# Will this change to a Trainium2 kernel pass its check?

The kernel runs 3 model parts in a row (pe, gru, lumina) on the 8 cores of one Trainium2 chip. It is written with Tile and Bass and kept as a source tree under src/, which a build step joins into one file. The check builds it, runs it in the instruction-level simulator with the race detector on, and compares the outputs with a reference. The source before the change passes.

## The change

~~~diff
--- a/src/common/arena.py
+++ b/src/common/arena.py
@@ -12,8 +12,6 @@
         self.used = used
     def __getitem__(self, name):
         self.used.add(name)
-        return super().__getitem__(name)
-    def read(self, name):
         return super().__getitem__(name)
 class Arena:
     def __init__(self, nc):
--- a/src/gru/load.py
+++ b/src/gru/load.py
@@ -26,5 +26,5 @@
         k["gb_ol"].append(stream.load(sp, t["gb_ol"][32 * g : 32 * g + 32, :], ins["gru_b_o"][at : at + c.OUT_W].partition_broadcast(32)))
     return k
 def last_rows(nc, t, stream):
-    return [stream.load(nc.sync, t["gxl"][32 * g : 32 * g + 32, :], t.read("y_g")[64:96, c.OUT_W * (g % 2) : c.OUT_W * (g % 2) + c.OUT_W]) for g in range(4)]
+    return [stream.load(nc.sync, t["gxl"][32 * g : 32 * g + 32, :], t["y_g"][64:96, c.OUT_W * (g % 2) : c.OUT_W * (g % 2) + c.OUT_W]) for g in range(4)]
 
--- a/src/gru/out.py
+++ b/src/gru/out.py
@@ -25,7 +25,8 @@
     v = nc.vector
     for ticket in tk["gb_o"] + tk["gb_ol"] + tk["gxl"]:
         stream.need(v, ticket)
-    s.rs.up(v.tensor_tensor(out=t["gyp"][:, :], in0=t.read("y_g")[0:64, 0:768], in1=t["gb_o"][:, :], op=ALU.add))
+    s.y0.wait(v, 1)
+    s.rs.up(v.tensor_tensor(out=t["gyp"][:, :], in0=t["y_g"][0:64, 0:768], in1=t["gb_o"][:, :], op=ALU.add))
     s.rs.up(v.tensor_tensor(out=t["gxl"][:, :], in0=t["gxl"][:, :], in1=t["gb_ol"][:, :], op=ALU.add))
 def add_early(nc, a, t, s):
     s.rs.wait(nc.vector, 1)
--- a/src/gru/section.py
+++ b/src/gru/section.py
@@ -8,19 +8,21 @@
 FREES = (5, 11, 17, 19)
 def section(tc, a, t, k, ins, stream, tk, every):
     nc = tc.nc
-    s = Sems(tc, "g", own="ho fin", pe="pb pt pr pz pn pe pl dn fm ht bt", act="r z n hl da kp", dve="dv h t1 t2 zh om on hm yp yl fy y st fi fo hr rs",
+    s = Sems(tc, "g", own="ho fin", pe="pb pt pr pz pn pe pl dn fm ht bt yr", act="r z n hl da kp y0", dve="y1 dv h t1 t2 zh om on hm yp yl fy y st fi fo hr rs",
              pool="rv rp")
     done = {}
     a.used.clear()
     with tc.tile_critical(name="gru", done=done):
-        tk["gxl"] = load.last_rows(nc, t, stream)
         e = iter(range(mlp.M))
         for b in range(3):
             drive.all_rows(nc, a, t, s, stream, tk, b)
         drive.first_state(nc, a, t, k, s, stream, tk)
         for b in range(3, 6):
             drive.all_rows(nc, a, t, s, stream, tk, b)
-        down_e(nc, a, t, s, e, 5)
+        s.da.wait(nc.tensor, 2)
+        s.dv.wait(nc.tensor, 3)
+        mlp.turn_back(nc, a, t, k, s)
+        down_e(nc, a, t, s, e, 3)
         for gate in (0, 2, 1):
             drive.share(nc, a, t, s, stream, tk, 0, gate)
         for step in range(c.STEPS):
@@ -39,18 +41,10 @@
             recur.turn_state(nc, a, t, k, s, step, "on")
             down_e(nc, a, t, s, e, 2 if step + 1 < c.STEPS else 0)
         out.last(nc, a, t, s)
-        tk |= {"lw_o": [], "lw_gu": []}
-        for part in range(3):
-            s.dn.wait(nc.sync, part + 1)
-            tk["lw_o"] += l_load.w_o(nc, t, ins, stream, part)
-            if part < 2:
-                s.hm.wait(nc.sync, 2 * part + 3)
-                tk["lw_gu"].append(l_load.gate_up(nc, t, ins, stream, part))
-        s.dn.wait(nc.sync, 4)
-        tk |= l_load.rows(nc, t, every, stream)
         recur.store_rest(nc, a, t, s, 0)
         for b in (1, 3, 5):
             drive.store_all(nc, a, t, s, b)
+        mlp.store_rows(nc, a, t, s, 0)
         for step in range(c.STEPS):
             if step:
                 recur.keep(nc, t, s, step)
@@ -62,6 +56,19 @@
         recur.store_main(nc, a, t, s, 0)
         for b in (0, 2, 4):
             drive.store_all(nc, a, t, s, b)
+        mlp.store_rows(nc, a, t, s, 1)
+        s.y0.wait(nc.sync, 1)
+        s.y1.wait(nc.sync, 1)
+        tk["gxl"] = load.last_rows(nc, t, stream)
+        tk |= {"lw_o": [], "lw_gu": []}
+        for part in range(3):
+            s.dn.wait(nc.sync, part + 1)
+            tk["lw_o"] += l_load.w_o(nc, t, ins, stream, part)
+            if part < 2:
+                s.hm.wait(nc.sync, 2 * part + 3)
+                tk["lw_gu"].append(l_load.gate_up(nc, t, ins, stream, part))
+        s.dn.wait(nc.sync, 4)
+        tk |= l_load.rows(nc, t, every, stream)
         for step in range(c.STEPS):
             recur.products(nc, a, t, s, step)
             recur.store_main(nc, a, t, s, step + 1)
--- a/src/pe/front.py
+++ b/src/pe/front.py
@@ -7,19 +7,19 @@
 def names(op, *numbers):
     return " ".join(f"{op}{n}" for n in numbers)
 LAST = attention.PER * len(attention.BLOCKS)
-PE = """H14 T0 H8 T1 H5 c0 H3 T2 B K0 c1 T3 Q0 c2 T4 x0 V0 c3 T5 c4 T6 K1 c5 T7 T8 y0 K2 T9 x1 V1 k0 q0
+PE = """H6 A H8 T0 H8 T1 H5 c0 H3 T2 B K0 c1 T3 Q0 c2 T4 x0 V0 c3 T5 c4 T6 K1 c5 T7 T8 y0 K2 T9 x1 V1 k0 q0
         K3 x2 V2a x3 V2b k1 k2 s0 Q1a V3a s1 s2 w0 Q1b k3 s3 w1 V3b y1 q1 s4 w2 V4 w3 s5 w4 s6 w5 Q2a s7 s8 w6 Q2b
         s9 w7 y2 s10 w8 q2 s11 w9
         """ + " ".join(f"s{n + 2} w{n}" for n in range(10, LAST - 2)) + f" w{LAST - 2} w{LAST - 1}"
 ACT = "T0 T1 c0 W T2 B K0 c1 T3 Q0 c2 T4 V0 c3 T5 c4 T6 K1 c5 T7 T8 K2 T9 V1 K3 V2 e0 e1 e2 Q1 e3 V3 e4 V4 e5 e6 e7 Q2 " + names("e", *range(8, LAST))
-DVE = """S0 G0 N0 S1 G1 S2 N1 G2 A W N2 S3 G3 S4 N3 G4 S5 x0 N4 G5 S6 X0 N5 G6 S7 N6 G7 S8 N7 G8 S9 N8 G9 y0 x1 N9
+DVE = """S0 G0 A N0 S1 G1 S2 N1 G2 W N2 S3 G3 S4 N3 G4 S5 x0 N4 G5 S6 X0 N5 G6 S7 N6 G7 S8 N7 G8 S9 N8 G9 y0 x1 N9
          Y0 X1 x2 k0 x3 X2 q0 X3 Z0 k1 k2 k3 y1 q1 Y1 Z1 d0 y2 Y2 Z2 q2 d1 d2 d3 d4"""
 POOL = "R0 R1 D0 R2 D1 R3 D2 R4 D3 R5 D4 R6 D5 R7 R8 R9"
 TURNS = Turns(pe=PE, act=ACT, dve=DVE)
 UNIT = {"K": 0, "Q": 1, "k": 0, "q": 1, "x": 0, "y": 1, "X": 0, "Y": 1}
 def section(tc, a, t, k, ins, stream):
     nc, tk = tc.nc, {}
-    s = Sems(tc, "pf", own="ws fg fin", pe="bm tr ct pj rt nr pv st2 po fl qt", act="be ht cs qb vv ex ln qs",
+    s = Sems(tc, "pf", own="ws fg fin", pe="gt bm tr ct pj rt nr pv st2 po fl qt", act="be ht cs qb vv ex ln qs",
              dve="vec st ag hr t1 qc ro sq nk kb bd cl fm rc nd", pool="ve rs cd bz")
     def pe(order):
         for op, i, part in steps(order):
@@ -30,6 +30,8 @@
                 ln_a.transpose(nc, a, t, k, s, i)
             elif op == "B":
                 ln_a.biases(nc, a, t, s, stream, tk)
+            elif op == "A":
+                ln_a.turn_vectors(nc, a, t, s, stream, tk)
             elif op == "H":
                 warm(nc, a, t, i, 7)
             elif op in "xy":
@@ -70,7 +72,7 @@
             elif op == "N":
                 ln_a.normalize(nc, t, s, i)
             elif op == "A":
-                ln_a.gain(nc, t, s, stream, tk)
+                ln_a.gain(nc, a, t, s)
             elif op == "W":
                 ln_a.scale_weights(nc, t, s, stream, tk, nc.vector, range(4, 8))
             elif op in "xy":
@@ -95,11 +97,11 @@
     with tc.tile_critical(name="pe_front", done=done):
         tk.update(l_load.cond(nc, t, ins, stream))
         tk.update(load.first(nc, t, ins, stream))
-        load.tables(nc, t, ins, stream, tk, nc.gpsimd, 0)
+        for j in range(2):
+            load.tables(nc, t, ins, stream, tk, nc.gpsimd, j)
         pe("H6 M")
         mod.silu(nc, a, t, s)
         nc.scalar.preload_act_table_set("natural_log_exp_and_others")
-        load.tables(nc, t, ins, stream, tk, nc.scalar, 1)
         tk.update(load.second(nc, t, s, ins, stream, tk))
         tk.update(l_load.modulation(nc, t, ins, stream))
         s.bz.up(nc.gpsimd.memset(t["bvrow"][:, :], 0.0))
--- a/src/pe/ln_a.py
+++ b/src/pe/ln_a.py
@@ -3,14 +3,22 @@
 from src.pe import config as c
 AF = mybir.ActivationFunctionType
 ALU = mybir.AluOpType
-def gain(nc, t, s, stream, tk):
-    stream.need(nc.vector, tk["gb"][0])
-    s.vec.up(nc.vector.tensor_copy(t["gain"][:, :], t["gb_a"][:, 0, :]))
+def turn_vectors(nc, a, t, s, stream, tk):
+    for j, ticket in enumerate(tk["gb"]):
+        stream.need(nc.tensor, ticket)
+        for ch in range(c.K):
+            last = nc.tensor.matmul(a.bank(5, 1, at=8 * j + ch), lhsT=t["gb_row"][:, j, ch :: c.K], rhs=t["ones"][0:1, 0:1], start=True, stop=True, skip_group_check=True)
+    s.gt.up(last)
+def gain(nc, a, t, s):
+    s.gt.wait(nc.vector, 1)
+    nc.vector.tensor_copy(t["gain"][:, :], a.bank(5, 8))
+    s.vec.up(nc.vector.tensor_copy(t["gb_a"][:, :], a.bank(5, 8, at=8)))
 def biases(nc, a, t, s, stream, tk):
     pe = nc.tensor
-    for ticket in [tk["gb"][1]] + tk["w"] + tk["b"]:
+    for ticket in tk["w"] + tk["b"]:
         stream.need(pe, ticket)
-    b_a, one = t["gb_a"][:, 1, :], t["ones"][0:1, 0:1]
+    s.vec.wait(pe, 1)
+    b_a, one = t["gb_a"], t["ones"][0:1, 0:1]
     for m in range(2):
         for ch in range(c.K):
             pe.matmul(a.bank(6, 1, at=m), lhsT=t["wraw"][:, m, ch, :], rhs=b_a[:, ch : ch + 1], start=ch == 0, stop=False)
--- a/src/pe/load.py
+++ b/src/pe/load.py
@@ -11,7 +11,7 @@
         k["x", i] = stream.load(sp, t["x"][:, i, :], x[:, i, :])
         for m, name in weights.get(i, ()):
             k["w"].append(stream.load(sp, t["wraw"][:, m, :, :], ins[name].rearrange("(p j) n -> p j n", j=8)))
-    k["gb"] = [stream.load(act, t["gb_a"][:, j, :], ins[name].rearrange("(p j) -> p j", j=8)) for j, name in enumerate(("pe_g_a", "pe_b_a"))]
+    k["gb"] = [stream.load(act, t["gb_row"][:, j, :], ins[name][:].partition_broadcast(1)) for j, name in enumerate(("pe_g_a", "pe_b_a"))]
     k["b"] = [stream.load(act, t["braw"][:, j, :], ins[name][:].partition_broadcast(1)) for j, name in enumerate(("pe_b_q", "pe_b_k", "pe_b_v"))]
     return k
 def own_rows(nc, t, ins):
--- a/src/pe/mlp.py
+++ b/src/pe/mlp.py
@@ -35,16 +35,20 @@
     s.dn.wait(nc.vector, i + 1)
     s.xm.wait(nc.vector, 2)
     s.yt.up(nc.vector.scalar_tensor_tensor(t["gxT"][:, ch, :], g_part(a, i), t["vec"][:, 48 + ch : 49 + ch], t["xT"][:, ch, :], ALU.mult, ALU.add))
-def turn_back(nc, a, t, k, s, which):
-    s.ge.wait(nc.tensor, M)
-    for i in which:
-        ch = CHUNKS[i]
-        s.yt.wait(nc.tensor, i + 1)
-        last = nc.tensor.transpose(a.bank_bf(4, 128, rows=slice(0, 96), at=128 * ch), t["gxT"][:, ch, :], k.ident)
-    s.yr.up(last)
-def store_rows(nc, a, t, s):
-    s.yr.wait(nc.scalar, s.yr.count())
-    s.y.up(nc.scalar.copy(t["y_g"][:, :], a.bank_bf(4, 1024, rows=slice(0, 96))))
+ROW_BANKS = (5, 7)
+def turn_back(nc, a, t, k, s):
+    for ch in range(8):
+        last = nc.tensor.transpose(a.bank_bf(ROW_BANKS[ch // 4], 128, rows=slice(0, 96), at=128 * (ch % 4)), t["gxT"][:, ch, :], k.ident)
+        if ch % 4 == 3:
+            s.yr.up(last)
+def store_rows(nc, a, t, s, half):
+    eng = nc.vector if half else nc.scalar
+    s.yr.wait(eng, half + 1)
+    out, ps = t["y_g"][:, 512 * half : 512 * half + 512], a.bank_bf(ROW_BANKS[half], 512, rows=slice(0, 96))
+    if half:
+        s.y1.up(eng.tensor_copy(out, ps))
+    else:
+        s.y0.up(eng.copy(out, ps))
 def down_e(nc, a, t, i):
     for n in range(2):
         last = nc.tensor.matmul(a.bank(6, rows=slice(64 * n, 64 * n + 64)), lhsT=t["hid"][:, i, 96:160], rhs=t["w_down"][:, i, 512 * n : 512 * n + 512], start=i == 0, stop=False, skip_group_check=True)
--- a/src/pe/mlp_section.py
+++ b/src/pe/mlp_section.py
@@ -6,7 +6,7 @@
 from src.pe import ln_m, mlp
 def section(tc, a, t, k, ins, stream, tk, every):
     nc = tc.nc
-    s = Sems(tc, "pm", own="ge yt y fin", pe="mt gt lt lp up dn yr", pool="ld", dve="mc lf lw lc se gm xm lq ls lb lf2")
+    s = Sems(tc, "pm", own="ge yt fin", pe="mt gt lt lp up dn", pool="ld", dve="mc lf lw lc se gm xm lq ls lb lf2")
     done = {}
     a.used.clear()
     with tc.tile_critical(name="pe_mlp", done=done):
@@ -31,10 +31,8 @@
         s.lc.wait(nc.tensor, 1)
         for i in range(8):
             mlp.down_g(nc, a, t, s, stream, tk, i)
-        mlp.turn_back(nc, a, t, k, s, range(8))
         for m in range(mlp.M):
             mlp.gelu(nc, a, t, s, m)
-        mlp.store_rows(nc, a, t, s)
         tables.duplicate(nc, t, s, stream, tk)
         s.gm.up(nc.vector.memset(t["gh0"][:, :], 0.0))
         ln_m.residual(nc, a, t, s)
@@ -47,5 +45,5 @@
         for i in range(8):
             fold.projections(nc, t, s, stream, tk, range(3 * i, 3 * i + 3) if i < 2 else range(i + 4, i + 5))
             mlp.finish_g(nc, a, t, s, i)
-        close(nc, a, s, done, "dve act pe pool", [(s.ge, ["hid"]), (s.yt, ["gxT", 0, 1]), (s.y, ["y_g", 2])], [every])
+        close(nc, a, s, done, "dve act pe pool", [(s.ge, ["hid", 2]), (s.yt, ["gxT", 0, 1])], [every])
 
--- a/src/pe/out.py
+++ b/src/pe/out.py
@@ -2,14 +2,11 @@
 from src.pe import config as c
 def buffers(nc):
     return nc.dram_tensor("y0_g", [c.ROWS - c.FIRST, c.D], BF), nc.dram_tensor("y0_e", [c.FIRST, c.D], BF)
-def sends_g(t, buf):
-    place = lambda rank: buf[:, :].rearrange("(t r i) f -> r t i f", t=6, r=8)[rank]
-    return [(place, t["y_g"][:, :])]
-def sends_e(t, buf):
-    place = lambda rank: buf[:, :].rearrange("(r m) (n f) -> r n m f", r=8, n=2)[rank]
-    return [(place, t["y_e"][:, :])]
-def store_g(nc, bufs, out, here):
-    return nc.sync.dma_start(out=out[c.FIRST :, :], in_=bufs[0][:, :], cond=here)
-def store_e(nc, bufs, out, here):
-    return nc.sync.dma_start(out=out[0 : c.FIRST, :], in_=bufs[1][:, :], cond=here)
+def sends(t, bufs):
+    g = lambda rank: bufs[0][:, :].rearrange("(t r i) f -> r t i f", t=6, r=8)[rank]
+    e = lambda rank: bufs[1][:, :].rearrange("(r m) (n f) -> r n m f", r=8, n=2)[rank]
+    return [(g, t["y_g"][:, :]), (e, t["y_e"][:, :])]
+def store(nc, bufs, out, here):
+    return (nc.sync.dma_start(out=out[c.FIRST :, :], in_=bufs[0][:, :], cond=here),
+            nc.sync.dma_start(out=out[0 : c.FIRST, :], in_=bufs[1][:, :], cond=here))
 
--- a/src/pe/plan.py
+++ b/src/pe/plan.py
@@ -16,7 +16,8 @@
     "vec": ("D", 3136, (128, 64), F32),
     "lbd": ("D", 3776, (128, 8), F32),
     "gain": ("D", 3328, (128, 8), F32),
-    "gb_a": ("D", 3424, (128, 2, 8), BF),
+    "gb_a": ("D", 3424, (128, 8), BF),
+    "gb_row": ("D", 34816, (1, 2, 1024), BF),
     "mv": ("D", 3456, (128, 16, 2), F32),
     "rs": ("D", 3584, (128, 16), F32),
     "beff": ("D", 3648, (128, 4), F32),
--- a/src/schedule.py
+++ b/src/schedule.py
@@ -44,23 +44,22 @@
     mlp_section.section(tc, a, t, k, ins, stream, tk, every)
     tc.no_sync_barrier()
     y0, y1 = pe_out.buffers(nc), gru_out.buffer(nc)
-    to_first(tc, pe_out.sends_g(t, y0[0]), [y0[0][:, :]], "y0")
-    tc.no_sync_barrier()
     def before_norm():
         tc.no_sync_barrier()
         gru_section.section(tc, a, t, k, ins, stream, tk, every)
     arrived = exchange.gather(tc, t["hn_all"][:, :, :, :], t["hn_own"][:, :, :], "R p q i -> S p R q i", hold=True, body=before_norm)
-    order.behind(tc, pe_out.store_g(nc, y0, outs[0], pid == 0), arrived, "as below")
     tc.no_sync_barrier()
-    to_first(tc, pe_out.sends_e(t, y0[1]) + gru_out.sends(t, y1), [y0[1][:, :], y1[:, :]], "y1")
+    to_first(tc, pe_out.sends(t, y0), [x[:, :] for x in y0], "y0")
     flag = l_true_max.load_flag(nc, t)
     def before_heads():
         sections.attend(tc, a, t, k, ins, stream, tk)
         l_true_max.again(tc, a, t, k, flag)
     exchange.scatter(tc, [(t["lrecv"][:, :, :, :], t["lsend"][:, :, :, :])], "R p S n i -> S p R n i", before_heads)
+    to_first(tc, gru_out.sends(t, y1), [y1[:, :]], "y1")
+    tc.no_sync_barrier()
     sections.project(tc, a, t, k, ins, stream, tk)
     arrived = exchange.gather(tc, t["lh2_all"][:, :, :, :], t["lh2_own"][:, :, :], "R p q i -> S p R q i")
-    for store in (pe_out.store_e(nc, y0, outs[0], pid == 0), nc.sync.dma_start(out=outs[1][:, :], in_=y1[:, :], cond=pid == 0)):
+    for store in (*pe_out.store(nc, y0, outs[0], pid == 0), nc.sync.dma_start(out=outs[1][:, :], in_=y1[:, :], cond=pid == 0)):
         order.behind(tc, store, arrived, "output stores run beside the layers' work, not beside the exchanges")
     sums = lambda u, body: exchange.scatter(tc, [(t[f"lpr{u}"][:, :], t[f"lps{u}"][:, :])], "R (S i) f -> S (R i) f", body)
     here = pid == 0, pid_act == 0
~~~

## Review

Nothing has been printed yet beyond the change itself. This call is to show the order of the section in src/gru/section.py to line 80 before the change: what stands on each engine and which waits surround the loads, the stores and the products.

~~~text
$ cat -n src/gru/section.py | sed -n '1,80p'
1	from src.common.sems import Sems, close
2	from src.common.warm import warm
3	from src.gru import config as c
4	from src.gru import drive, load, out, recur
5	from src.lumina import fold, ln
6	from src.lumina import load as l_load
7	from src.pe import mlp
8	FREES = (5, 11, 17, 19)
9	def section(tc, a, t, k, ins, stream, tk, every):
10	    nc = tc.nc
11	    s = Sems(tc, "g", own="ho fin", pe="pb pt pr pz pn pe pl dn fm ht bt", act="r z n hl da kp", dve="dv h t1 t2 zh om on hm yp yl fy y st fi fo hr rs",
12	             pool="rv rp")
13	    done = {}
14	    a.used.clear()
15	    with tc.tile_critical(name="gru", done=done):
16	        tk["gxl"] = load.last_rows(nc, t, stream)
17	        e = iter(range(mlp.M))
18	        for b in range(3):
19	            drive.all_rows(nc, a, t, s, stream, tk, b)
20	        drive.first_state(nc, a, t, k, s, stream, tk)
21	        for b in range(3, 6):
22	            drive.all_rows(nc, a, t, s, stream, tk, b)
23	        down_e(nc, a, t, s, e, 5)
24	        for gate in (0, 2, 1):
25	            drive.share(nc, a, t, s, stream, tk, 0, gate)
26	        for step in range(c.STEPS):
27	            for gate in (0, 2, 1):
28	                recur.state_share(nc, a, t, s, stream, tk, step, gate)
29	            if step + 1 < c.STEPS:
30	                drive.share(nc, a, t, s, stream, tk, step + 1, 0)
31	                down_e(nc, a, t, s, e, 1)
32	                drive.share(nc, a, t, s, stream, tk, step + 1, 2)
33	                warm(nc, a, t, 1)
34	            else:
35	                out.early(nc, a, t, s, stream, tk)
36	            recur.turn_state(nc, a, t, k, s, step, "zh")
37	            if step + 1 < c.STEPS:
38	                drive.share(nc, a, t, s, stream, tk, step + 1, 1)
39	            recur.turn_state(nc, a, t, k, s, step, "on")
40	            down_e(nc, a, t, s, e, 2 if step + 1 < c.STEPS else 0)
41	        out.last(nc, a, t, s)
42	        tk |= {"lw_o": [], "lw_gu": []}
43	        for part in range(3):
44	            s.dn.wait(nc.sync, part + 1)
45	            tk["lw_o"] += l_load.w_o(nc, t, ins, stream, part)
46	            if part < 2:
47	                s.hm.wait(nc.sync, 2 * part + 3)
48	                tk["lw_gu"].append(l_load.gate_up(nc, t, ins, stream, part))
49	        s.dn.wait(nc.sync, 4)
50	        tk |= l_load.rows(nc, t, every, stream)
51	        recur.store_rest(nc, a, t, s, 0)
52	        for b in (1, 3, 5):
53	            drive.store_all(nc, a, t, s, b)
54	        for step in range(c.STEPS):
55	            if step:
56	                recur.keep(nc, t, s, step)
57	            recur.gates(nc, a, t, s, step)
58	            recur.store_rest(nc, a, t, s, step + 1)
59	        for ticket in tk["gh0"]:
60	            stream.need(nc.vector, ticket)
61	        s.h.up(nc.vector.tensor_copy(t["gh"][:, :], t["gh0"][:, :]))
62	        recur.store_main(nc, a, t, s, 0)
63	        for b in (0, 2, 4):
64	            drive.store_all(nc, a, t, s, b)
65	        for step in range(c.STEPS):
66	            recur.products(nc, a, t, s, step)
67	            recur.store_main(nc, a, t, s, step + 1)
68	            if step == 3:
69	                out.residuals(nc, t, s, stream, tk)
70	        out.add_last(nc, a, t, s)
71	        s.yl.wait(nc.vector, 1)
72	        ln.stats(nc, t, s, t["gyl"][:, :])
73	        out.add_early(nc, a, t, s)
74	        down_e(nc, a, t, s, e, 5)
75	        ln.mix(nc, a, t, k, s, 2)
76	        ln.unmix(nc, a, t, s, 2)
77	        ln.rstd(nc, t, k, s)
78	        ln.normalize_first(nc, t, s)
79	        down_e(nc, a, t, s, e, 5)
80	        ln.transpose(nc, a, t, k, s, t["lh1"], 2, 3)
~~~

Lines 1 to 80 of src/gru/section.py gave the engine order but not the PSUM banks. This call is to find out in src/gru/drive.py which banks all_rows, share, first_state and store_all use, and which semaphores they wait on.

~~~text
$ cat -n src/gru/drive.py | sed -n '1,70p'
1	from src.gru import config as c
2	R, Z, N = 0, 1, 2
3	BLOCK, BANKS = 384, (0, 1, 2, 5, 7, 3)
4	def rows(g):
5	    return slice(32 * g, 32 * g + 32)
6	def selectors(nc, t, k, s):
7	    s.se.up(nc.vector.memset(t["gsel"][:, :, :], 0.0))
8	    s.se.wait(nc.vector, 1)
9	    nc.vector.memset(t["gsel"][96:97, :, :], 1.0)
10	    s.se.up(nc.vector.tensor_copy(t["gsel"][0:96, :, 0:16], k.ident[0:96, 0:96].rearrange("p (t i) -> p t i", t=c.STEPS)))
11	def all_rows(nc, a, t, s, stream, tk, b):
12	    pe = nc.tensor
13	    if b == 0:
14	        for ticket in tk["w_in"]:
15	            stream.need(pe, ticket)
16	    if b == 5:
17	        s.hm.wait(pe, 1)
18	    at = BLOCK * b
19	    out = a.bank(BANKS[b], BLOCK, rows=slice(0, 96))
20	    for q in range(c.K):
21	        last = pe.matmul(out, lhsT=t["gxT"][:, q, :], rhs=t["w_in"][:, q, at : at + BLOCK], start=q == 0, stop=q == c.K - 1)
22	    s.pb.up(last)
23	def driven(t, at, w):
24	    return t["gdrz"][:, at : at + w] if at < 1536 else t["gdn"][:, at - 1536 : at - 1536 + w]
25	def store_all(nc, a, t, s, b):
26	    src, out = a.bank(BANKS[b], BLOCK, rows=slice(0, 96)), driven(t, BLOCK * b, BLOCK)[0:96]
27	    if b % 2:
28	        s.pb.wait(nc.scalar, b + 1)
29	        s.da.up(nc.scalar.copy(out, src))
30	    else:
31	        s.pb.wait(nc.vector, b + 1)
32	        s.dv.up(nc.vector.tensor_copy(out, src))
33	def share(nc, a, t, s, stream, tk, step, gate):
34	    pe = nc.tensor
35	    for ticket in tk["gb"]:
36	        stream.need(pe, ticket)
37	    (s.r, s.z, s.t2)[gate].wait(pe, step)
38	    s.dv.wait(pe, gate + 1)
39	    s.da.wait(pe, gate + 1)
40	    for g in range(c.FOLD):
41	        pe.matmul(a.bank(gate, c.W, rows(g)), lhsT=t["gsel"][:, step, :], rhs=driven(t, c.D * gate + c.W * g, c.W), start=True, stop=gate == 2, skip_group_check=True)
42	def first_state(nc, a, t, k, s, stream, tk):
43	    for ticket in tk["gh0"]:
44	        stream.need(nc.tensor, ticket)
45	    s.h.wait(nc.tensor, 1)
46	    s.pt.up(turn(nc, a, t["gh0"], k, True, True))
47	def turn(nc, a, part, k, start, stop):
48	    nc.tensor.matmul(a.bank(3, 128), lhsT=part[:, 0:128], rhs=k.ident, start=start, stop=stop, skip_group_check=True)
49	    for half in range(2):
50	        last = nc.tensor.matmul(a.bank(4, 128, rows=slice(64 * half, 64 * half + 64)), lhsT=part[:, 128:192], rhs=k.ident, start=start, stop=stop, skip_group_check=True)
51	    return last
~~~

The section order is known to line 80, while the waits inside recur are not. This call is to find out which banks and semaphores state_share, turn_state, store_rest, store_main, gates and products in src/gru/recur.py use.

~~~text
$ cat -n src/gru/recur.py | sed -n '1,80p'
1	from concourse import mybir
2	from src.gru import config as c
3	from src.gru.drive import N, R, Z, rows, turn
4	AF = mybir.ActivationFunctionType
5	ALU = mybir.AluOpType
6	def state_share(nc, a, t, s, stream, tk, step, gate):
7	    pe = nc.tensor
8	    if step == 0 and gate == 0:
9	        for ticket in tk["w_back"]:
10	            stream.need(pe, ticket)
11	    if gate == 0:
12	        s.hm.wait(pe, step + 1)
13	        s.hl.wait(pe, 2 * step + 2)
14	    at = c.D * gate
15	    for q in range(c.K):
16	        for g in range(c.FOLD):
17	            out = a.bank(gate, c.W, rows(g), at=c.W if gate == 2 else 0)
18	            last = pe.matmul(out, lhsT=t["ghT"][:, step, q, :], rhs=t["w_back"][:, q, at + c.W * g : at + c.W * g + c.W],
19	                             start=gate == 2 and q == 0, stop=q == c.K - 1, skip_group_check=True)
20	    (s.pr, s.pz, s.pn)[gate].up(last)
21	def gates(nc, a, t, s, step):
22	    s.pr.wait(nc.scalar, step + 1)
23	    s.t1.wait(nc.scalar, step)
24	    s.r.up(nc.scalar.activation(t["gr"][:, :], a.bank(R, c.W), AF.Sigmoid))
25	    s.pz.wait(nc.scalar, step + 1)
26	    s.om.wait(nc.scalar, step)
27	    s.z.up(nc.scalar.activation(t["gz"][:, :], a.bank(Z, c.W), AF.Sigmoid))
28	    s.t2.wait(nc.scalar, step + 1)
29	    s.on.wait(nc.scalar, step)
30	    s.n.up(nc.scalar.activation(t["gn"][:, :], t["gt"][:, :], AF.Tanh))
31	def products(nc, a, t, s, step):
32	    v = nc.vector
33	    s.r.wait(v, step + 1)
34	    s.pn.wait(v, step + 1)
35	    s.n.wait(v, step)
36	    s.t1.up(v.tensor_tensor(out=t["gt"][:, :], in0=a.bank(N, c.W, at=c.W), in1=t["gr"][:, :], op=ALU.mult))
37	    s.t1.wait(v, step + 1)
38	    s.t2.up(v.tensor_tensor(out=t["gt"][:, :], in0=a.bank(N, c.W), in1=t["gt"][:, :], op=ALU.add))
39	    s.z.wait(v, step + 1)
40	    s.h.wait(v, step + 1)
41	    s.pt.wait(v, step + 1)
42	    s.zh.up(v.tensor_tensor(out=t["gzh"][:, :], in0=t["gz"][:, :], in1=t["gh"][:, :], op=ALU.mult))
43	    s.om.up(v.tensor_scalar(t["gom"][:, :], t["gz"][:, :], -1.0, 1.0, ALU.mult, ALU.add))
44	    s.n.wait(v, step + 1)
45	    s.om.wait(v, step + 1)
46	    s.on.up(v.tensor_tensor(out=t["gon"][:, :], in0=t["gom"][:, :], in1=t["gn"][:, :], op=ALU.mult))
47	def turn_state(nc, a, t, k, s, step, which):
48	    if which == "zh":
49	        s.zh.wait(nc.tensor, step + 1)
50	        turn(nc, a, t["gzh"], k, True, False)
51	    else:
52	        s.on.wait(nc.tensor, step + 1)
53	        s.pt.up(turn(nc, a, t["gon"], k, False, True))
54	def cut(x):
55	    return x.rearrange("p (g i) -> p g i", g=c.FOLD)
56	def store_main(nc, a, t, s, n):
57	    s.pt.wait(nc.vector, n + 1)
58	    if n < c.STEPS:
59	        s.hm.up(nc.vector.tensor_copy(t["ghT"][:, n, 0:4, :], cut(a.bank(3, 128))))
60	        if n:
61	            s.on.wait(nc.vector, n)
62	            s.h.up(nc.vector.tensor_tensor(out=t["gh"][:, :], in0=t["gzh"][:, :], in1=t["gon"][:, :], op=ALU.add))
63	    else:
64	        s.hm.up(nc.vector.tensor_copy(t["glast"][:, 0:4, 16:32], cut(a.bank(3, 128))[:, :, 0:16]))
65	def store_rest(nc, a, t, s, n):
66	    s.pt.wait(nc.scalar, n + 1)
67	    for half in range(2):
68	        p = slice(64 * half, 64 * half + 64)
69	        src = cut(a.bank(4, 128, rows=p))[:, half::2, :]
70	        if n < c.STEPS:
71	            s.hl.up(nc.scalar.copy(t["ghT"][p, n, 4:6, :], src))
72	        else:
73	            s.hl.up(nc.scalar.copy(t["glast"][p, 4:6, 16:32], src[:, :, 0:16]))
74	def keep(nc, t, s, n):
75	    s.hm.wait(nc.scalar, n + 1)
76	    s.hl.wait(nc.scalar, 2 * n + 2)
77	    src = t["ghT"][:, n, :, 0:16]
78	    out = t["gtr"][:, :, 16 * n - 16 : 16 * n] if n < 5 else t["glast"][:, :, 0:16]
79	    s.kp.up(nc.scalar.copy(out, src))
~~~

The change replaces one line of the pe plan and adds one: gb_a shrinks and gb_row appears at offset 34816 of region D. This call is to find out which tiles src/pe/plan.py places in region D near that offset.

~~~text
$ cat -n src/pe/plan.py | sed -n '1,80p'
1	from src.common.arena import BF, F32, I32
2	PLAN = {
3	    "x": ("A", 0, (128, 10, 1024), BF),
4	    "hT": ("A", 20480, (128, 8, 1280), BF),
5	    "wraw": ("A", 40960, (128, 3, 8, 128), BF),
6	    "wqkv": ("A", 47104, (128, 3, 8, 128), BF),
7	    "hrow0": ("A", 53248, (128, 1024), BF),
8	    "hrow1": ("A", 55296, (128, 1024), BF),
9	    "hrow2": ("D", 30720, (128, 1024), BF),
10	    "qk0": ("A", 57344, (128, 2, 1280), BF),
11	    "csrow": ("A", 62464, (128, 2, 10, 32), BF),
12	    "w_down": ("A", 0, (128, 32, 1024), BF),
13	    "w_up0": ("B", 0, (128, 8, 2048), BF),
14	    "w_up1": ("B", 32768, (128, 8, 2048), BF),
15	    "w_o": ("C", 0, (128, 8, 1024), BF),
16	    "vec": ("D", 3136, (128, 64), F32),
17	    "lbd": ("D", 3776, (128, 8), F32),
18	    "gain": ("D", 3328, (128, 8), F32),
19	    "gb_a": ("D", 3424, (128, 2, 8), BF),
20	    "mv": ("D", 3456, (128, 16, 2), F32),
21	    "rs": ("D", 3584, (128, 16), F32),
22	    "beff": ("D", 3648, (128, 4), F32),
23	    "raw": ("D", 3680, (128, 2, 12), F32),
24	    "ksm": ("D", 3360, (128, 16), F32),
25	    "fm": ("D", 3808, (128, 8), F32),
26	    "flag": ("D", 3840, (1, 1), I32),
27	    "fmx": ("D", 2912, (128, 2, 3), F32),
28	    "cosT": ("D", 4096, (128, 1280), BF),
29	    "sinT": ("D", 6656, (128, 1280), BF),
30	    "Q": ("D", 9216, (128, 1280), BF),
31	    "K": ("D", 11776, (128, 1280), BF),
32	    "csdup": ("D", 19456, (128, 2, 10, 128), BF),
33	    "V": ("D", 14336, (128, 10, 192), BF),
34	    "bvrow": ("D", 18176, (128, 128), BF),
35	    "braw": ("D", 28672, (1, 3, 128), BF),
36	    "sq0": ("D", 25600, (128, 512), BF),
37	    "sq1": ("D", 26624, (128, 512), BF),
38	    "rope_tmp": ("D", 32768, (128, 2, 512), BF),
39	    "PT": ("D", 19456, (128, 3, 1024), BF),
40	    "nmx": ("D", 27648, (128, 10, 2), BF),
41	    "nmT": ("D", 28160, (128, 256), BF),
42	    "rc": ("D", 30720, (128, 2, 256), F32),
43	    "cl": ("D", 61440, (128, 2, 256), F32),
44	    "send": ("D", 34816, (128, 8, 160), BF),
45	    "recv": ("D", 37376, (128, 8, 160), BF),
46	    "xo_g": ("D", 39936, (96, 1024), BF),
47	    "xo_e": ("D", 41984, (128, 512), BF),
48	    "ls_a": ("D", 43008, (128, 1024), BF),
49	    "b_down": ("D", 46848, (1, 1024), BF),
50	    "b_o": ("D", 49152, (1, 1024), BF),
51	    "ls_m": ("D", 53248, (1, 1024), BF),
52	    "xb_g": ("D", 55296, (96, 1024), F32),
53	    "xb_e": ("D", 59392, (128, 512), F32),
54	    "h2T": ("D", 61440, (128, 8, 160), BF),
55	    "ones": ("D", 64000, (128, 128), BF),
56	    "vrow": ("D", 64256, (64, 128), BF),
57	    "hid": ("D", 4096, (128, 32, 160), BF),
58	    "lb_o": ("D", 19456, (1, 1024), BF),
59	    "xT": ("D", 19456, (128, 8, 96), F32),
60	    "tmp_e": ("D", 16640, (128, 512), F32),
61	    "h2_g": ("D", 25600, (96, 1024), BF),
62	    "h2_e": ("D", 27648, (128, 512), BF),
63	    "y_g": ("D", 28672, (96, 1024), BF),
64	    "y_e": ("D", 30720, (128, 512), BF),
65	}
~~~

Hazards so far: gb_row at D 34816 shares bytes with send, banks 5 and 7 take drive rows and then turned rows, y_g is read later. The change moves the y_g send past the gather and the y1 send past the scatter in src/schedule.py. This call is to find out what stands around those lines, what the barriers separate and which body runs in which exchange.

~~~text
$ cat -n src/schedule.py | sed -n '1,80p'
1	from src.common import exchange, order
2	from src.common.arena import Arena
3	from src.common.consts import Consts
4	from src.common.first import to_first
5	from src.common.sems import Sems
6	from src.common.stream import Stream
7	from src.gru import out as gru_out
8	from src.gru import section as gru_section
9	from src.gru.plan import PLAN as GRU_PLAN
10	from src.lumina import attention_true_max as l_true_max
11	from src.lumina import mod, sections
12	from src.lumina import out as l_out
13	from src.lumina.plan import EARLY as LUMINA_EARLY
14	from src.lumina.plan import PLAN as LUMINA_PLAN
15	from src.pe import attention_true_max, back, front, load, mlp_section
16	from src.pe import out as pe_out
17	from src.pe.plan import PLAN as PE_PLAN
18	def run(tc, ins, outs):
19	    nc = tc.nc
20	    Sems.start()
21	    a = Arena(nc)
22	    k = Consts(tc, a)
23	    t = a.place(PE_PLAN)
24	    a.place(LUMINA_EARLY)
25	    a.place(GRU_PLAN)
26	    a.place(LUMINA_PLAN)
27	    nc.vector.memset(t["ones"][:, :], 1.0)
28	    nc.vector.memset(t["V"][:, :, 64:128], 1.0)
29	    k.early(nc)
30	    k.sums(nc)
31	    tc.no_sync_barrier()
32	    stream = Stream(tc)
33	    def before_mix():
34	        tk = front.section(tc, a, t, k, ins, stream)
35	        tc.no_sync_barrier()
36	        load.own_rows(nc, t, ins)
37	        pid = nc.sync.partition_id()
38	        tc.no_sync_barrier()
39	        attention_true_max.again(tc, a, t, k)
40	        return tk, (pid, nc.scalar.partition_id())
41	    tk, (pid, pid_act) = exchange.scatter(tc, [(t["recv"][:, :, :], t["send"][:, :, :])], body=before_mix)
42	    back.section(tc, a, t, k, ins, stream, tk)
43	    every = mod.gather(tc, t)
44	    mlp_section.section(tc, a, t, k, ins, stream, tk, every)
45	    tc.no_sync_barrier()
46	    y0, y1 = pe_out.buffers(nc), gru_out.buffer(nc)
47	    to_first(tc, pe_out.sends_g(t, y0[0]), [y0[0][:, :]], "y0")
48	    tc.no_sync_barrier()
49	    def before_norm():
50	        tc.no_sync_barrier()
51	        gru_section.section(tc, a, t, k, ins, stream, tk, every)
52	    arrived = exchange.gather(tc, t["hn_all"][:, :, :, :], t["hn_own"][:, :, :], "R p q i -> S p R q i", hold=True, body=before_norm)
53	    order.behind(tc, pe_out.store_g(nc, y0, outs[0], pid == 0), arrived, "as below")
54	    tc.no_sync_barrier()
55	    to_first(tc, pe_out.sends_e(t, y0[1]) + gru_out.sends(t, y1), [y0[1][:, :], y1[:, :]], "y1")
56	    flag = l_true_max.load_flag(nc, t)
57	    def before_heads():
58	        sections.attend(tc, a, t, k, ins, stream, tk)
59	        l_true_max.again(tc, a, t, k, flag)
60	    exchange.scatter(tc, [(t["lrecv"][:, :, :, :], t["lsend"][:, :, :, :])], "R p S n i -> S p R n i", before_heads)
61	    sections.project(tc, a, t, k, ins, stream, tk)
62	    arrived = exchange.gather(tc, t["lh2_all"][:, :, :, :], t["lh2_own"][:, :, :], "R p q i -> S p R q i")
63	    for store in (pe_out.store_e(nc, y0, outs[0], pid == 0), nc.sync.dma_start(out=outs[1][:, :], in_=y1[:, :], cond=pid == 0)):
64	        order.behind(tc, store, arrived, "output stores run beside the layers' work, not beside the exchanges")
65	    sums = lambda u, body: exchange.scatter(tc, [(t[f"lpr{u}"][:, :], t[f"lps{u}"][:, :])], "R (S i) f -> S (R i) f", body)
66	    here = pid == 0, pid_act == 0
67	    sums(0, lambda: sections.first_tile(tc, a, t, k, stream, tk))
68	    sections.second_tile(tc, a, t, k, stream, tk)
69	    l_out.send(tc, t, 0, lambda: sections.finish(tc, a, t, k, 0))
70	    sums(1, lambda: sections.second_down(tc, a, t, k, stream, tk))
71	    l_out.send(tc, t, 1, lambda: sections.finish(tc, a, t, k, 1))
72	    for u in range(2):
73	        l_out.store(nc, t, outs[2], u, here)
~~~

The order of src/gru/section.py showed out.early, out.last and out.residuals without their contents. This call is to find out which banks and tiles src/gru/out.py writes, and which tiles its sends read after the section.

~~~text
$ cat -n src/gru/out.py | sed -n '1,70p'
1	from concourse import mybir
2	from src.common.arena import BF
3	from src.gru import config as c
4	ALU = mybir.AluOpType
5	HALVES = ((0, 512, 5), (512, 256, 7))
6	def early(nc, a, t, s, stream, tk):
7	    s.kp.wait(nc.tensor, 4)
8	    for ticket in tk["gw_o"]:
9	        stream.need(nc.tensor, ticket)
10	    for at, w, bank in HALVES:
11	        for q in range(c.K):
12	            last = nc.tensor.matmul(a.bank(bank, w, rows=slice(0, 64)), lhsT=t["gtr"][:, q, :], rhs=t["gw_o"][:, q, at : at + w], start=q == 0, stop=q == c.K - 1)
13	        s.pe.up(last)
14	def last(nc, a, t, s):
15	    s.kp.wait(nc.tensor, 5)
16	    s.hm.wait(nc.tensor, c.STEPS + 1)
17	    s.hl.wait(nc.tensor, 2 * c.STEPS + 2)
18	    s.r.wait(nc.tensor, c.STEPS)
19	    for q in range(c.K):
20	        for g in range(4):
21	            at = c.OUT_W * (g % 2)
22	            last = nc.tensor.matmul(a.bank(0, c.OUT_W, rows=slice(32 * g, 32 * g + 32)), lhsT=t["glast"][:, q, :], rhs=t["gw_o"][:, q, at : at + c.OUT_W], start=q == 0, stop=q == c.K - 1, skip_group_check=True)
23	    s.pl.up(last)
24	def residuals(nc, t, s, stream, tk):
25	    v = nc.vector
26	    for ticket in tk["gb_o"] + tk["gb_ol"] + tk["gxl"]:
27	        stream.need(v, ticket)
28	    s.rs.up(v.tensor_tensor(out=t["gyp"][:, :], in0=t.read("y_g")[0:64, 0:768], in1=t["gb_o"][:, :], op=ALU.add))
29	    s.rs.up(v.tensor_tensor(out=t["gxl"][:, :], in0=t["gxl"][:, :], in1=t["gb_ol"][:, :], op=ALU.add))
30	def add_early(nc, a, t, s):
31	    s.rs.wait(nc.vector, 1)
32	    for i, (at, w, bank) in enumerate(HALVES):
33	        s.pe.wait(nc.vector, i + 1)
34	        s.yp.up(nc.vector.tensor_tensor(out=t["gyp"][:, at : at + w], in0=a.bank(bank, w, rows=slice(0, 64)), in1=t["gyp"][:, at : at + w], op=ALU.add))
35	def add_last(nc, a, t, s):
36	    s.pl.wait(nc.vector, 1)
37	    s.rs.wait(nc.vector, 2)
38	    s.yl.up(nc.vector.tensor_tensor(out=t["gyl"][:, :], in0=a.bank(0, c.OUT_W), in1=t["gxl"][:, :], op=ALU.add))
39	def buffer(nc):
40	    return nc.dram_tensor("y1_all", [c.STEPS * 128, c.D], BF)
41	def sends(t, buf):
42	    rows = buf[:, :].rearrange("(t r i) f -> r t i f", t=c.STEPS, r=8)
43	    out = [(lambda rank: rows[rank, 0:4], t["gyp"][:, :])]
44	    for g in range(2):
45	        cols = slice(c.OUT_W * g, c.OUT_W * g + c.OUT_W)
46	        out.append((lambda rank, cols=cols: rows[rank, 4:6, :, cols], t["gyl"][32 * g : 32 * g + 32, :]))
47	    return out
~~~

The plan and the to_first calls leave open how an exchange is ordered with the body and with later sends. This call asks what src/common/exchange.py does for gather, hold, scatter and body.

~~~text
$ cat -n src/common/exchange.py | sed -n '1,70p'
1	ALL = [list(range(8))]
2	def nothing():
3	    return None
4	def scatter(tc, pairs, pattern="R p S f -> S p R f", body=nothing):
5	    with tc.collective(replica_groups=ALL, shared_outs=[r for r, _ in pairs], sems=len(pairs)) as cc:
6	        made = body()
7	        for (recv, send), sem in zip(pairs, cc.sems):
8	            n = cc.remote_dma_broadcast_einops(recv, send, remote_sem=sem, rearrange=pattern)
9	            cc.wait_inc(sem, n, acquire=[recv])
10	    return made
11	def gather(tc, recv, send, pattern="R p f -> S p R f", hold=False, body=nothing):
12	    with tc.collective(replica_groups=ALL, shared_outs=[recv], sems=1) as cc:
13	        body()
14	        n = cc.remote_dma_broadcast_einops(recv, send, remote_sem=cc.sems[0], repeat=pattern)
15	        return cc.wait_inc(cc.sems[0], n, acquire=[recv], block_collective=hold)
16	def publish(tc, sends, wholes, stream="outputs", body=nothing):
17	    with tc.collective(replica_groups=ALL, shared_outs=wholes, sems=1, stream=stream) as cc:
18	        body()
19	        n = 0
20	        for recv, send, pattern, sizes in sends:
21	            n += cc.remote_dma_broadcast_einops(recv, send, remote_sem=cc.sems[0], repeat=pattern, sizes=sizes)
22	        cc.wait_inc(cc.sems[0], n, acquire=wholes)
~~~

New hazard: gb_row spans D 34816 to 38912 and recv starts at 37376. This call asks what the end of the section in src/pe/front.py queues and closes.

~~~text
$ cat -n src/pe/front.py | sed -n '94,150p'
94	    attention_true_max.expect_to_skip(tc)
95	    with tc.tile_critical(name="pe_front", done=done):
96	        tk.update(l_load.cond(nc, t, ins, stream))
97	        tk.update(load.first(nc, t, ins, stream))
98	        load.tables(nc, t, ins, stream, tk, nc.gpsimd, 0)
99	        pe("H6 M")
100	        mod.silu(nc, a, t, s)
101	        nc.scalar.preload_act_table_set("natural_log_exp_and_others")
102	        load.tables(nc, t, ins, stream, tk, nc.scalar, 1)
103	        tk.update(load.second(nc, t, s, ins, stream, tk))
104	        tk.update(l_load.modulation(nc, t, ins, stream))
105	        s.bz.up(nc.gpsimd.memset(t["bvrow"][:, :], 0.0))
106	        pool(POOL)
107	        pe(PE)
108	        act(ACT)
109	        dve(DVE)
110	        attention.report(nc, a, t, s)
111	        s.pv.wait(nc.sync, 5)
112	        s.pj.wait(nc.sync, 7)
113	        tk["w_mod"].append(l_load.w_mod(nc, t, ins, stream, 2))
114	        s.ro.wait(nc.sync, 7)
115	        tk["w_down"] = load.down(nc, t, ins, stream, range(6, 8))
116	        close(nc, a, s, done, "dve act pe pool", [(s.fg, ["flag", "send"])])
117	    return tk
~~~

The gru section showed warm at line 33 without a bank argument. This call asks which bank src/common/warm.py takes by default.

~~~text
$ grep -rnE . src/common
src/common/first.py:1:from concourse import mybir
src/common/first.py:2:from concourse.libnrt import get_dma_mask_from_physical, logical_to_physical_core_id
src/common/first.py:3:from concourse.replica_groups import CoreAddress
src/common/first.py:4:from src.common.exchange import ALL
src/common/first.py:5:CORES, NODE = 8, 128
src/common/first.py:6:def route(core):
src/common/first.py:7:    rank = core % CORES
src/common/first.py:8:    there = logical_to_physical_core_id(core - rank, 0)
src/common/first.py:9:    return rank, CoreAddress.from_physical(there), get_dma_mask_from_physical(logical_to_physical_core_id(core, 0), there)
src/common/first.py:10:def to_first(tc, sends, wholes, stream):
src/common/first.py:11:    total = len(sends) * sum(bin(route(core)[2]).count("1") for core in range(CORES))
src/common/first.py:12:    with tc.collective(replica_groups=ALL, shared_outs=wholes, sems=1, stream=stream) as cc:
src/common/first.py:13:        for arm in tc.SwitchCoreId([mybir.EngineType.Pool], n=NODE):
src/common/first.py:14:            rank, first, mask = route(arm.logical)
src/common/first.py:15:            for place, source in sends:
src/common/first.py:16:                cc.remote_dma(place(rank), source, remote_sem=cc.sems[0], pid=first.pnc, routing_id=first.rid, dma_engine_mask=mask)
src/common/first.py:17:            if rank == 0:
src/common/first.py:18:                cc.wait_inc(cc.sems[0], total, acquire=wholes)
src/common/norm.py:1:from concourse import mybir
src/common/norm.py:2:ALU = mybir.AluOpType
src/common/norm.py:3:def fold_in(nc, mv):
src/common/norm.py:4:    return nc.vector.scalar_tensor_tensor(mv[:, 1:2], mv[:, 0:1], mv[:, 0:1], mv[:, 1:2], ALU.mult, ALU.add)
src/common/norm.py:5:def fold_mix(nc, ps, mix, mv):
src/common/norm.py:6:    return nc.tensor.matmul(ps, lhsT=mix, rhs=mv, start=True, stop=True)
src/common/norm.py:7:def fold_out(nc, mv):
src/common/norm.py:8:    return nc.vector.scalar_tensor_tensor(mv[:, 1:2], mv[:, 0:1], mv[:, 0:1], mv[:, 1:2], ALU.mult, ALU.subtract)
src/common/norm.py:9:def rstd(nc, var, out, mhalf, eps, sem, sign=1.0):
src/common/norm.py:10:    if sign == 1.0:
src/common/norm.py:11:        first = nc.gpsimd.tensor_scalar(out, var, eps, None, ALU.add)
src/common/norm.py:12:    else:
src/common/norm.py:13:        first = nc.gpsimd.tensor_scalar(out, var, sign, eps, ALU.mult, ALU.add)
src/common/norm.py:14:    sem.wait(nc.gpsimd, sem.up(first))
src/common/norm.py:15:    return nc.gpsimd.tensor_tensor(out=out, in0=out, in1=mhalf, op=ALU.pow)
src/common/norm.py:16:def normalize(nc, out, x, mean, r):
src/common/norm.py:17:    return nc.vector.tensor_scalar(out, x, mean, r, ALU.subtract, ALU.mult)
src/common/warm.py:1:def warm(nc, a, t, n, bank=7, times=4):
src/common/warm.py:2:    ones = t["ones"][:, :].unsqueeze(1).broadcast_to([128, times, 128])
src/common/warm.py:3:    for _ in range(n):
src/common/warm.py:4:        nc.tensor.matmul(a.bank(bank, 128 * times).rearrange("p (n c) -> p n c", n=times), lhsT=t["ones"][:, :], rhs=ones, start=True, stop=True)
src/common/arena.py:1:from concourse import mybir
(279 lines in all)
~~~

Warm takes bank 7 by default, and the front queues gb_row inside the scatter. The front runs as body inside the collective whose shared_outs is recv, and gb_row covers part of recv's bytes there. This call asks where lib/concourse defines collective and how it uses shared_outs.

~~~text
$ grep -rnE 'shared_outs|def collective|class .*Collective' lib/concourse
(library or docs, not printed)
~~~

The earlier library list named TileCollectiveContext at lib/concourse/tile.py line 603, and this asks which lines of that file enter, release and acquire, to find whether the release precedes the body's accesses to recv's bytes.

~~~text
$ grep -rnE '__enter__|release=|def _enter|def _arrive|entry barrier|ready signal|lazily|_ready|first (remote|send)|overlap' lib/concourse/tile.py
(library or docs, not printed)
~~~

The grep pointed to lines 2414 to 2500 of lib/concourse/tile.py for the release of the ready signal. This call asks whether it precedes the body.

~~~text
$ cat -n lib/concourse/tile.py | sed -n '2408,2487p'
(library or docs, not printed)
~~~

In tile.py, lines 2477 to 2487, opening a collective traces its first ready signal, at high priority; unless the groups are HBM sibling pairs, its release= lists the collective's shared_ins and shared_outs. The open question is what the race detector reports for gb_row and recv.

## Verdict

1. The change loads pe_g_a and pe_b_a into gb_row, turns them on PE into bank 5, moves the y_g rows from pe_mlp to the gru section, and moves the sends.
2. Gru banks 5 and 7: da 2 and dv 3 guard the turned rows. The warm at section.py 33 follows the PE wait t2 1, which stands behind store_rows 1 on vector; out.early follows kp 4 on scalar. Closed, given completion in order on each engine.
3. y_g: sync waits y0 and y1 before gxl; residuals waits y0 and the gxl ticket. Closed.
4. gb_row is D 34816 plus 2*1024*2 = 4096, ending at 38912. recv begins at 37376. schedule.py 41 runs the front as body of the scatter with shared_outs recv, and tile.py 2480 to 2487 signals readiness on entry, before that body. A peer that finishes its front may write recv while this core loads or reads pe_b_a in gb_row. Semaphores gt, vec and fin are local and order no peer. This weighs most: likely a data race.

Forecast: data race.

## The check

~~~text
tile_stack_pe_gru_lumina.py: 50 modules, 2257 lines
E   concourse.bass_interp.WorkerRaceCondition: Worker process crashed during simulation: 2 (exit code 1), 3 (exit code 1), 4 (exit code 1), 5 (exit code 1), 6 (exit code 1), 7 (exit code 1), 8 (exit code 1)
E   Worker 2 raised bass_rust.RaceCondition: Multi-core race on timed_kernel/recv_149: prior op issued by core 1, current op issued by core 0 (detected on core 1)
E   WRITE(timed_kernel/recv_149) without proper synchronization with prior op READ(timed_kernel/gb_row_123) which is core 1 PE instruction #22, but this WRITE is only synchronized with core 1 PE instructions through #0.
E   Prior Instruction I-466 :  PE Matmult wait:S[load_Activation_2]>=16 out=[dt.float32@banks45_set+520:[[1024, 128], [1, 1]]] in=[dt.bfloat16@timed_kernel/ones_159_set:[[128, 1], [1, 1]], dt.bfloat16@timed_kernel/gb_row_123_set+1024:[[2048, 1], [8, 128]]] start_tensor_calc=True stop_tensor_calc=True tile_size=(32, 128) tile_position=(0, 0)  layer=timed_kernel
E   Current Instruction I-2044 :  PL RemoteDMABroadcastHostgenTriggerAnt wait:S[monotonic_255]>=R[Pool_monotonic_255_cnt] out=[dt.bfloat16@timed_kernel/recv_149_set:[[1280, 128], [1, 1280]]] in=[dt.bfloat16@timed_kernel/send_148_set:[[1280, 128], [1, 1280]]] contiguous_bytes=320 remote_sem=101 remote_sem_name=collective_0_88 local_sem_update=SyncUpdate(sync_type='semaphore', id=226, ant_name='DMAHOSTGEN1_88', update_mode='sem-add-imm', update_value=16, update_reg=None) src_stride_d=320 src_stride_i=262144 src_stride_j=0 dst_stride_s=320 dst_stride_i=262144 dst_stride_j=0 dim_i=128 dim_j=1 dst_shared=False cce=0 cce_dtype=0 replica_group_size=8 port_peer_only=False  layer=timed_kernel
E   Prior READ AP: PhysicalAccessPattern(ap=[[2048, 1], [8, 128]], offset=1024, dtype=dt.bfloat16, dynamic_ap_info=None, memref='timed_kernel/gb_row_123', memsetref='timed_kernel/gb_row_123_set', shape_register=None, bass_ap=None)
E   Current WRITE AP: PhysicalAccessPattern(ap=[[1280, 128], [1, 160]], offset=0, dtype=dt.bfloat16, dynamic_ap_info=None, memref='timed_kernel/recv_149', memsetref='timed_kernel/recv_149_set', shape_register=None, bass_ap=None)
E   Shadow view of prior READ:88
E   Shadow view of current WRITE:801
E   Prior Instruction Traceback:
E     File "test_sim_stack_pe_gru_lumina.py", line 1161, in test_tile_stack_pe_gru_lumina
E       _rtest()
E     File "test_sim_stack_pe_gru_lumina.py", line 867, in test_tile_stack_pe_gru_lumina
E       _ret = tile_stack_pe_gru_lumina_kernel(tc, ins, outs)
E     File "src/main.py:8, in tile_stack_pe_gru_lumina_kernel
E       schedule__run(tc, ins, outs)
E     File "src/schedule.py:41, in schedule__run
E       tk, (pid, pid_act) = common_exchange__scatter(tc, [(t["recv"][:, :, :], t["send"][:, :, :])], body=before_mix)
E     File "src/common/exchange.py:6, in common_exchange__scatter
E       made = body()
E     File "src/schedule.py:34, in before_mix
E       tk = pe_front__section(tc, a, t, k, ins, stream)
E     File "src/pe/front.py:109, in pe_front__section
E       pe(pe_front__PE)
E     File "src/pe/front.py:34, in pe
E       pe_ln_a__turn_vectors(nc, a, t, s, stream, tk)
E     File "src/pe/ln_a.py:10, in pe_ln_a__turn_vectors
E       last = nc.tensor.matmul(a.bank(5, 1, at=8 * j + ch), lhsT=t["gb_row"][:, j, ch :: pe_config__K], rhs=t["ones"][0:1, 0:1], start=True, stop=True, skip_group_check=True)
E   Current Instruction Traceback:
E     File "test_sim_stack_pe_gru_lumina.py", line 1161, in test_tile_stack_pe_gru_lumina
E       _rtest()
E     File "test_sim_stack_pe_gru_lumina.py", line 867, in test_tile_stack_pe_gru_lumina
E       _ret = tile_stack_pe_gru_lumina_kernel(tc, ins, outs)
E     File "src/main.py:8, in tile_stack_pe_gru_lumina_kernel
E       schedule__run(tc, ins, outs)
E     File "src/schedule.py:41, in schedule__run
E       tk, (pid, pid_act) = common_exchange__scatter(tc, [(t["recv"][:, :, :], t["send"][:, :, :])], body=before_mix)
E     File "src/common/exchange.py:8, in common_exchange__scatter
E       n = cc.remote_dma_broadcast_einops(recv, send, remote_sem=sem, rearrange=pattern)
E     File "concourse/tile.py", line 989, in remote_dma_broadcast_einops
E     File "concourse/bass.py", line 830, in remote_dma_broadcast_einops
E   (The other workers' errors are in this exception's `raised`, and on stderr.)
1 failed
~~~

## Finding the cause

The check reported the race of gb_row's read with a peer's write of recv, as weighed. The pe plan gives xb_g D 55296 to 59392, exactly 4096 bytes. This call asks which lines of src touch xb_g.

~~~text
$ grep -rnE 'xb_g|"xb_|gdrz|gom"|f"x|5[5-9][0-9]{3}' src
src/pe/proj.py:40:    s.xc.up(nc.scalar.copy(t["xb_" + own][:, 512 * n : 512 * n + 512], place(a, own, n)))
src/pe/mlp.py:67:    s.y.up(v.tensor_tensor(out=t["y_e"][:, :], in0=t["xb_e"][:, :], in1=t["tmp_e"][:, :], op=ALU.add))
src/pe/plan.py:8:    "hrow1": ("A", 55296, (128, 1024), BF),
src/pe/plan.py:10:    "qk0": ("A", 57344, (128, 2, 1280), BF),
src/pe/plan.py:53:    "xb_g": ("D", 55296, (96, 1024), F32),
src/pe/plan.py:54:    "xb_e": ("D", 59392, (128, 512), F32),
src/pe/ln_m.py:49:    s.hr.up(norm.normalize(nc, t["h2_" + own][:, :], t["xb_" + own][:, :], mv(t, own)[:, 0:1], rs(t, own)))
src/pe/ln_m.py:85:        x = t["xb_g"][:, 512 * half + 128 * ch : 512 * half + 128 * ch + 128]
src/gru/drive.py:24:    return t["gdrz"][:, at : at + w] if at < 1536 else t["gdn"][:, at - 1536 : at - 1536 + w]
src/gru/recur.py:43:    s.om.up(v.tensor_scalar(t["gom"][:, :], t["gz"][:, :], -1.0, 1.0, ALU.mult, ALU.add))
src/gru/recur.py:46:    s.on.up(v.tensor_tensor(out=t["gon"][:, :], in0=t["gom"][:, :], in1=t["gn"][:, :], op=ALU.mult))
src/gru/plan.py:5:    "gw_o": ("B", 55296, (128, 6, 768), BF),
src/gru/plan.py:10:    "gdrz": ("D", 55296, (97, 1536), BF),
src/gru/plan.py:23:    "gom": ("D", 58368, (128, 192), F32),
src/gru/load.py:19:            "gb": [stream.load(sp, t["gdrz"][96:97, :], ins["gru_b_in"][0:1536].partition_broadcast(1)),
src/lumina/plan.py:58:    "lsend": ("A", 58016, (128, 8, 2, 32), BF),
src/lumina/plan.py:59:    "lrecv": ("A", 59040, (128, 8, 2, 32), BF),
src/lumina/plan.py:71:    "lout0": ("B", 55296, (128, 1536), BF),
src/lumina/plan.py:72:    "lout1": ("B", 58368, (128, 1536), BF),
~~~

A new place for gb_row must be free from the first load until turn A on PE has read it. This call asks which tiles src/pe/load.py loads in the front and from which queue.

~~~text
$ cat -n src/pe/load.py | sed -n '1,60p'
1	from concourse import bass
2	from src.common import rope
3	from src.pe import config as c
4	VECS = (("pe_g_m", 0, 8), ("pe_b_m", 8, 8), ("pe_b_up", 16, 32), ("pe_ls_m", 48, 8), ("pe_b_down", 56, 8))
5	def first(nc, t, ins, stream):
6	    k = {"w": [], "cs": []}
7	    sp, act = nc.sync, nc.scalar
8	    x = ins["pe_x"].rearrange("(n p) d -> p n d", p=128)
9	    weights = {2: ((1, "pe_w_k"), (0, "pe_w_q")), 3: ((2, "pe_w_v"),)}
10	    for i in range(c.TILES):
11	        k["x", i] = stream.load(sp, t["x"][:, i, :], x[:, i, :])
12	        for m, name in weights.get(i, ()):
13	            k["w"].append(stream.load(sp, t["wraw"][:, m, :, :], ins[name].rearrange("(p j) n -> p j n", j=8)))
14	    k["gb"] = [stream.load(act, t["gb_row"][:, j, :], ins[name][:].partition_broadcast(1)) for j, name in enumerate(("pe_g_a", "pe_b_a"))]
15	    k["b"] = [stream.load(act, t["braw"][:, j, :], ins[name][:].partition_broadcast(1)) for j, name in enumerate(("pe_b_q", "pe_b_k", "pe_b_v"))]
16	    return k
17	def own_rows(nc, t, ins):
18	    pid = nc.gpsimd.partition_id()
19	    g = ins["pe_x"][c.FIRST :, :].rearrange("(t s) d -> t s d", t=c.STEPS)
20	    for s in range(c.STEPS):
21	        nc.gpsimd.dma_start(out=t["xo_g"][16 * s : 16 * s + 16, :], in_=g[s, bass.ds(pid * 16, 16), :])
22	    for n in range(2):
23	        nc.gpsimd.dma_start(out=t["xo_e"][64 * n : 64 * n + 64, :], in_=ins["pe_x"][bass.ds(pid * 64, 64), 512 * n : 512 * n + 512])
24	def tables(nc, t, ins, stream, tk, queue, j):
25	    tk["cs"] += rope.load(stream, queue, ins[("pe_cos", "pe_sin")[j]], t["csrow"], j, ((0, 4), (512, 4), (1024, 2)))
26	def second(nc, t, s, ins, stream, tk):
27	    k = {}
28	    for ticket in tk["w"] + tk["cs"] + tk["gb"] + tk["b"]:
29	        stream.need(nc.sync, ticket)
30	    k["vec"] = [stream.load(nc.sync, t["vrow"][row : row + n, :], ins[name].rearrange("(c p) -> c p", p=128)) for name, row, n in VECS]
31	    k["ls_a"] = stream.load(nc.sync, t["ls_a"][:, :], ins["pe_ls_a"][:].partition_broadcast(128))
32	    w_o, w_up = (ins[n].rearrange("(c p) n -> p c n", p=128) for n in ("pe_w_o", "pe_w_up"))
33	    k["w_o"] = [stream.load(nc.sync, t["w_o"][:, 4 * m : 4 * m + 4, :], w_o[:, 4 * m : 4 * m + 4, :]) for m in range(2)]
34	    for half in range(2):
35	        k["w_up", half] = [stream.load(nc.sync, t[f"w_up{half}"][:, 2 * m : 2 * m + 2, :], w_up[:, 2 * m : 2 * m + 2, 2048 * half : 2048 * half + 2048]) for m in range(4)]
36	    k["row"] = {x: stream.load(nc.sync, t[x][:, :], ins[f"pe_{x}"][:].partition_broadcast(1)) for x in ("b_o", "ls_m", "b_down")}
37	    s.hr.wait(nc.sync, c.TILES)
38	    return k
39	def down(nc, t, ins, stream, parts):
40	    w = ins["pe_w_down"].rearrange("(c p) n -> p c n", p=128)
41	    return [stream.load(nc.sync, t["w_down"][:, 4 * m : 4 * m + 4, :], w[:, 4 * m : 4 * m + 4, :]) for m in parts]
~~~

The plans read so far list tiles of three modules, while Consts takes the arena as well. This call asks where src/common/consts.py places its tiles and whether any lies in region D near 55296.

~~~text
$ grep -rnE . src/common/consts.py
1:from concourse import mybir
2:from src.common.arena import BF, F32
3:ALU = mybir.AluOpType
4:AX = mybir.AxisListType
5:MATS = ("ident", "rot", "head_mean", "pick0", "pick1")
6:FOLDS = ("mix2", "mix4")
7:PLAN = {
8:    "cst": ("D", 0, (128, 5, 128), BF),
9:    "ident32": ("D", 1280, (128, 128), F32),
10:    "gmix": ("D", 1792, (128, 2, 128), F32),
11:    "mhalf": ("D", 2816, (128, 16), F32),
12:    "eps": ("D", 2880, (128, 8), F32),
13:}
14:class Consts:
15:    def __init__(self, tc, arena):
16:        nc = tc.nc
17:        t = arena.place(PLAN)
18:        self.t = t
19:        i32 = t["ident32"]
20:        nc.gpsimd.memset(i32[:, :], 0.0)
21:        nc.gpsimd.affine_select(out=i32[:, :], in_=i32[:, :], compare_op=ALU.not_equal, fill=1.0, base=0, pattern=[[-1, 128]], channel_multiplier=1)
22:        nc.vector.tensor_copy(self.ident, i32[:, :])
23:        nc.vector.memset(t["mhalf"][:, :], -0.5)
24:        nc.vector.memset(t["eps"][:, :], 1e-6)
25:    def __getattr__(self, name):
26:        if name in MATS:
27:            return self.t["cst"][:, MATS.index(name), :]
28:        if name in FOLDS:
29:            return self.t["gmix"][:, FOLDS.index(name), :]
30:        return self.t[{"eps6": "eps"}.get(name, name)]
31:    def early(self, nc):
32:        i32 = self.ident32
33:        for i in range(2):
34:            nc.vector.memset(self.head_mean[64 * i : 64 * i + 64, 64 - 64 * i : 128 - 64 * i], 0.0)
35:            nc.vector.memset(self.head_mean[64 * i : 64 * i + 64, 64 * i : 64 * i + 64], 1.0 / 64)
36:        nc.vector.tensor_copy(self.rot[:, 1::2], i32[:, 0::2])
37:        nc.vector.tensor_scalar(self.rot[:, 0::2], i32[:, 1::2], -1.0, None, ALU.mult)
38:    def sums(self, nc):
39:        i32, v = self.ident32, nc.vector
40:        for pick in (self.pick0, self.pick1):
(51 lines in all)
~~~

src/schedule.py runs own_rows and the fallback attention after the front and back.section after the scatter. This call asks whether src/pe/back.py orders the first write of xb_g behind the front section.

~~~text
$ cat -n src/pe/back.py | sed -n '1,60p'
1	from src.common.sems import Sems, close
2	from src.common.warm import warm
3	from src.lumina import load as l_load
4	from src.lumina import mod
5	from src.pe import ln_m, load, proj
6	def section(tc, a, t, k, ins, stream, tk):
7	    nc = tc.nc
8	    s = Sems(tc, "pb", own="h2 mv fin", pe="vt mb pj fm tr xr sd", act="vec xc", dve="pp wo st ag fi fo hr", pool="ve rs")
9	    done = {}
10	    a.used.clear()
11	    with tc.tile_critical(name="pe_back", done=done):
12	        mod.product(nc, a, t, s, stream, tk, range(12))
13	        mod.bias(nc, a, t, s, stream, tk)
14	        ln_m.vectors(nc, a, t, k, s, stream, tk)
15	        proj.seed(nc, a, t, k, s)
16	        proj.project(nc, a, t, s, "e")
17	        proj.project(nc, a, t, s, "g", 0)
18	        ln_m.fold_mix(nc, a, t, k, s)
19	        proj.project(nc, a, t, s, "g", 1)
20	        ln_m.turn_residual(nc, a, t, k, s, 0)
21	        ln_m.transpose(nc, a, t, k, s, "e")
22	        ln_m.turn_residual(nc, a, t, k, s, 1)
23	        ln_m.transpose(nc, a, t, k, s, "g")
24	        warm(nc, a, t, 4, 0)
25	        ln_m.store_vectors(nc, a, t, s)
26	        mod.store(nc, a, t, s)
27	        proj.keep(nc, a, t, s, "e")
28	        for n in range(2):
29	            proj.keep(nc, a, t, s, "g", n)
30	        for own in "eg":
31	            ln_m.store(nc, a, t, s, nc.scalar, own)
32	        proj.prepare(nc, t, s, stream, tk)
33	        proj.fold_scale(nc, t, s, stream, tk)
34	        ln_m.stats(nc, a, t, s, "e")
35	        ln_m.aggregate(nc, t, s, "e")
36	        ln_m.stats(nc, a, t, s, "g", 0)
37	        ln_m.fold_out(nc, a, t, s)
38	        ln_m.normalize(nc, t, s, "e")
39	        ln_m.stats(nc, a, t, s, "g", 1)
40	        ln_m.aggregate(nc, t, s, "g")
41	        ln_m.store(nc, a, t, s, nc.vector, "e")
42	        ln_m.normalize(nc, t, s, "g")
43	        ln_m.store(nc, a, t, s, nc.vector, "g")
44	        for own in "eg":
45	            ln_m.rstd(nc, t, k, s, own)
46	        s.sd.wait(nc.sync, 1)
47	        tk["w_down"] = load.down(nc, t, ins, stream, range(6)) + tk["w_down"]
48	        s.pj.wait(nc.sync, 3)
49	        tk |= l_load.gains(nc, t, ins, stream)
50	        close(nc, a, s, done, "dve act pe pool", [(s.mv, ["modv", 3])], most=s.h2)
~~~

Reads of src/pe/plan.py, src/gru/plan.py, src/lumina/plan.py and Consts showed xb_g, gdrz and gom on D 55296 to 59392; proj.py line 40 writes xb_g in the back section. The open question is whether gb_row at D 55296 passes the whole check.

The message names a write of recv by core 0 on core 1 against core 1's PE read of gb_row in turn_vectors at src/pe/ln_a.py line 10. The changed plan places gb_row at D 34816 with 2*1024*2 = 4096 bytes, so it ends at 38912, while recv starts at D 37376. The scatter at src/schedule.py line 41 signals on entry that peers may write recv, and runs front.section afterwards as its body. A peer that has finished its own front may then write recv before the read on this core: gt, vec and fin are local. The line that set it off is the new gb_row entry in src/pe/plan.py. D 55296 holds xb_g, which src/pe/proj.py line 40 writes in the back section, behind that section's PE products.

~~~diff
--- a/src/pe/plan.py
+++ b/src/pe/plan.py
@@ -17,7 +17,7 @@
     "lbd": ("D", 3776, (128, 8), F32),
     "gain": ("D", 3328, (128, 8), F32),
     "gb_a": ("D", 3424, (128, 8), BF),
-    "gb_row": ("D", 34816, (1, 2, 1024), BF),
+    "gb_row": ("D", 55296, (1, 2, 1024), BF),
     "mv": ("D", 3456, (128, 16, 2), F32),
     "rs": ("D", 3584, (128, 16), F32),
     "beff": ("D", 3648, (128, 4), F32),
~~~

The race between gb_row and recv disappears, since gb_row then ends at 55296 + 4096 = 59392, clear of send and recv. The kernel likely passes; a fault in the later sections remains possible.

~~~text
tile_stack_pe_gru_lumina.py: 50 modules, 2257 lines
Relative error of output 0 in the simulator: 3.136e-03
Relative error of output 1 in the simulator: 4.564e-03
Relative error of output 2 in the simulator: 5.014e-03
1 passed
~~~

## Why

In src/pe/plan.py the change placed gb_row at D 34816 with 4096 bytes, ending at 38912, while recv begins at D 37376. The scatter in src/schedule.py has recv in shared_outs and runs the front section as its body. RaceCondition named core 0's write of recv against core 1's PE read of gb_row in turn_vectors; the gt increment after that read is waited on by that core's vector engine and orders no peer. Moving gb_row to D 55296, the sole edit, made the check pass. That move also cleared send's bytes, so the run alone does not separate the two overlaps; the message names recv. In these runs, gb_row on recv's bytes inside the scatter's body raced with a peer's write, whereas the versions with the vectors clear of recv, in gb_a or the moved gb_row, passed.

Read before the verdict: src/gru/section.py:1-80, src/gru/drive.py:1-70, src/gru/recur.py:1-80, src/pe/plan.py:1-80, src/schedule.py:1-80, src/gru/out.py:1-70, src/common/exchange.py:1-70, src/pe/front.py:94-150, lib/concourse/tile.py:2408-2487.
